# Will this change to a Trainium2 kernel pass its check?

The kernel runs 3 model parts in a row (internlm, longf, tinymoe) on the 8 cores of one Trainium2 chip. It is written with Tile and Bass and kept as a source tree under src/, which a build step joins into one file. The check builds it, runs it in the instruction-level simulator with the race detector on, and compares the outputs with a reference. The source before the change passes.

## The change

~~~diff
--- a/src/common/program.py
+++ b/src/common/program.py
@@ -11,6 +11,7 @@
         self.marks = Marks(tc)
         self.stream = Stream(tc, self.marks)
         self.flips = Banks(self.arena, [0, 1])
+        self.spread = Banks(self.arena, [2, 3, 4, 5])
         self.pairs = Banks(self.arena, [2, 3])
         self.wide = Banks(self.arena, [2, 3, 4, 5], width=2)
         self.turns = Banks(self.arena, [5, 4])
--- a/src/internlm/attention.py
+++ b/src/internlm/attention.py
@@ -30,12 +30,12 @@
     count = i + 1
     turned = plan.weightsT.take()
     for g, engine in enumerate(engines):
-        bank = k.turns.take("turn", [P, count, P], BF16)
+        bank = (k.flips if count == TILES else k.turns).take("turn", [P, count, P], BF16)
         flip(k.nc, bank, [plan.weighted[i][g][:, j, :] for j in range(count)], k.consts.ident)
         copy(k.nc, engine, turned[:, :count, g, :], bank[:])
     plan.weighted[i] = turned
 def mix_values(k, plan, i):
-    out = k.mixes.take("mix", [HEAD, QUERIES, P], F32)
+    out = (k.sums if i == TILES - 1 else k.mixes).take("mix", [HEAD, QUERIES, P], F32)
     chain(k.nc, out[:], [(plan.v[:, j, :], plan.weighted[i][:, j]) for j in range(i + 1)])
     plan.mixed[i] = plan.mix.take()
     copy(k.nc, "act", plan.mixed[i][:], out[:])
--- a/src/internlm/loads.py
+++ b/src/internlm/loads.py
@@ -13,7 +13,7 @@
         yield Load(tile, tile[:], k.ins[f"internlm_{name}"][rows, :].rearrange("(i p) e -> p i e", p=P))
 def first_loads(k, plan):
     x = [Load(plan.x[i], plan.x[i][:], k.ins["internlm_x"][i * P : (i + 1) * P, :]) for i in range(TILES)]
-    yield Load(plan.gain_raw, plan.gain_raw[:], k.ins["internlm_g_a"][:].rearrange("(p s) -> p s", s=STEPS), "scalar")
+    yield Load(plan.gain_row, plan.gain_row[:], k.ins["internlm_g_a"][:].unsqueeze(0), "scalar")
     yield x[0]
     yield from projection_loads(k, plan, 0, (1, 2))
     yield x[1]
--- a/src/internlm/plan.py
+++ b/src/internlm/plan.py
@@ -1,4 +1,4 @@
-from src.common.arena import A, C, D, Ring
+from src.common.arena import A, B, C, D, Ring
 from src.common.memory import GATHERED, WORK, WORK_END, X_OWN, Y_ALL
 from src.common.types import BF16, CORES, F32, P
 from src.internlm.config import (
@@ -42,16 +42,18 @@
         self.far = k.nc.dram_tensor("far", [CORES, P, PACK], BF16)
         self.first_xT = a.sbuf("first_xT", [P, STEPS, P], BF16, A + 8192, "attn1-attn2")
         self.near_part = s.ring("near_part", [P, READ], BF16, 2, "attn1-attn2")
-        self.far_part = Ring(a, "far_part", [P, CORES, BOTH], BF16, A + 28_672, 2, "proj1-attn2")
         self.junk = Ring(a, "junk", [P, WIDTH], BF16, A + 24_576, 1, "load-attn1")
+        self.xg = Ring(a, "xg", [P, WIDTH], BF16, A + 28_672, 2, "load-attn1")
+        self.gain = a.sbuf("gain", [P, WIDTH], BF16, B + 25_600, "load-attn1")
+        self.gain_row = a.sbuf("gain_row", [1, WIDTH], BF16, B + 29_696, "load")
+        self.far_part = Ring(a, "far_part", [P, CORES, BOTH], BF16, B + 25_600, 2, "proj1-attn2")
         s = k.area(WORK, WORK_END)
         self.angles = [
             [s.take(name, [P, len(part), HEAD // 2], BF16, "load-attn1") for name in ("cos", "sin")] for part in ANGLE_PARTS
         ]
-        self.gain_raw = s.take("gain_raw", [P, STEPS], BF16, "load")
-        self.gain = s.take("gain", [P, STEPS], F32, "load-attn1")
         self.root = s.take("root", [P, TILES], F32, "load-attn1")
         self.mean_square = s.take("mean_square", [P, TILES], F32, "load-attn1")
+        self.squares = s.take("squares", [P, 2], F32, "load-attn1")
         self.raw = s.ring("raw", [P, TURNED, HEAD], BF16, 1, "attn1")
         self.qk = s.ring("qk", [P, TURNED, HEAD], BF16, 1, "attn1")
         self.part = s.ring("part", [P, 2, TURNED, HEAD], BF16, 1, "attn1")
@@ -61,7 +63,7 @@
         self.weightsT = s.ring("weightsT", [P, TILES, QUERIES, P], BF16, 1, "attn1")
         self.small = s.ring("small", [P, 4, QUERIES], F32, 4, "attn1")
         self.mix = k.area(X_OWN, Y_ALL).ring("mix", [P, QUERIES, P], BF16, TILES, "attn1-attn2")
-        self.flipped, self.projected, self.raws, self.heads = {}, {}, {}, {}
+        self.scaled, self.flipped, self.projected, self.raws, self.heads = {}, {}, {}, {}, {}
         self.scores, self.scored, self.weighted, self.mixed = {}, {}, {}, {}
     def angles_of(self, i):
         part = next(n for n, tiles in enumerate(ANGLE_PARTS) if i in tiles)
--- a/src/internlm/tokens.py
+++ b/src/internlm/tokens.py
@@ -2,29 +2,36 @@
 from src.common.evac import copy
 from src.common.norms import inverse_root, mean_square
 from src.common.pe import flip
-from src.common.types import BF16, P
-from src.internlm.config import CHUNKS, EPS, FAR_COLUMNS, NEAR_COLUMNS, READ, STEPS, WIDTH, spot
+from src.common.types import ALU, BF16, F32, P
+from src.internlm.config import EPS, FAR_COLUMNS, NEAR_COLUMNS, READ, STEPS, WIDTH, spot
 HALF = STEPS // 2
-def widen_gain(k, plan):
-    k.nc.vector.tensor_copy(plan.gain[:], plan.gain_raw[:])
-def scale_weights(k, plan, chunk, weights):
-    size = STEPS // CHUNKS
-    for n in range(size):
-        gain = plan.gain[:, chunk * size + n : chunk * size + n + 1]
-        for w in weights:
-            rows = plan.w[chunk][w][:, n, :]
-            k.nc.vector.tensor_scalar_mul(rows, rows, gain)
+def spread_gain(k, plan):
+    size = WIDTH // 4
+    for n in range(4):
+        columns, bank = slice(n * size, (n + 1) * size), k.spread.take("gain", [P, size], F32)
+        k.nc.tensor.matmul(bank[:], lhsT=k.consts.row(0, 1, P), rhs=plan.gain_row[:, columns], start=True, stop=True)
+        copy(k.nc, ("dve", "act")[n % 2], plan.gain[:, columns], bank[:])
+def scale_tokens(k, plan, i):
+    plan.scaled[i] = plan.xg.take()
+    k.nc.vector.tensor_tensor(plan.scaled[i][:], plan.x[i][:], plan.gain[:], ALU.mult)
+def square_half(k, plan, i, half):
+    columns = slice(half * WIDTH // 2, (half + 1) * WIDTH // 2)
+    mean_square(k.nc, plan.squares[:, half : half + 1], plan.x[i][:, columns], WIDTH, plan.junk.take()[:, columns])
+def add_squares(k, plan, i, core):
+    k.nc.gpsimd.tensor_tensor(plan.mean_square[:, i : i + 1], plan.squares[:, 0:1], plan.squares[:, 1:2], ALU.add)
+    roots(k, plan, i, core)
 def statistics(k, plan, i, core):
-    one = slice(i, i + 1)
-    mean_square(k.nc, plan.mean_square[:, one], plan.x[i][:], WIDTH, plan.junk.take()[:])
-    inverse_root(k.nc, plan.root[:, one], plan.mean_square[:, one], EPS, k.consts.half[:])
+    mean_square(k.nc, plan.mean_square[:, i : i + 1], plan.x[i][:], WIDTH, plan.junk.take()[:])
+    roots(k, plan, i, core)
+def roots(k, plan, i, core):
+    inverse_root(k.nc, plan.root[:, i : i + 1], plan.mean_square[:, i : i + 1], EPS, k.consts.half[:])
     mine = plan.x_far[:, spot(i)]
     k.nc.gpsimd.tensor_copy(mine[:, :FAR_COLUMNS], plan.x[i][:, bass.ds(core * FAR_COLUMNS + READ, FAR_COLUMNS)])
     if i == 0:
         k.nc.gpsimd.tensor_copy(mine[:, FAR_COLUMNS:], plan.x[i][:, bass.ds(core * NEAR_COLUMNS, NEAR_COLUMNS)])
 def flip_tokens(k, plan, i):
     xT = plan.flipped[i] = plan.xT.take() if i else plan.first_xT
-    blocks = plan.x[i][:].rearrange("t (p s) -> t s p", s=STEPS)
+    blocks = plan.scaled[i][:].rearrange("t (p s) -> t s p", s=STEPS)
     for half, engine in enumerate(("dve", "act")):
         bank = k.flips.take("flip", [P, HALF, P], BF16)
         flip(k.nc, bank, [blocks[:, half * HALF + s, :] for s in range(HALF)], k.consts.ident)
--- a/src/schedule.py
+++ b/src/schedule.py
@@ -59,9 +59,11 @@
         return {
             "load_w_o": lambda: self.load(loads1.output_loads(k, p, self.core)),
             "stats": lambda i: tokens1.statistics(k, p, i, self.pool_core),
+            "square": lambda i, half: tokens1.square_half(k, p, i, half),
+            "add_squares": lambda i: tokens1.add_squares(k, p, i, self.pool_core),
             "flip": lambda i: tokens1.flip_tokens(k, p, i),
-            "widen_gains": lambda: tokens1.widen_gain(k, p),
-            "scale": lambda c, *weights: tokens1.scale_weights(k, p, c, weights),
+            "spread_gain": lambda: tokens1.spread_gain(k, p),
+            "scale": lambda i: tokens1.scale_tokens(k, p, i),
             "kv": kv,
             "q": q,
             "raise_heads": lambda i: qkv1.scale_heads(k, p, i),
--- a/src/score.py
+++ b/src/score.py
@@ -6,8 +6,10 @@
 def step(name):
     return lambda *numbers, after=None: Step(name, numbers, after)
 stats = step("stats")
+square = step("square")
+add_squares = step("add_squares")
 flip = step("flip")
-widen_gains = step("widen_gains")
+spread_gain = step("spread_gain")
 score = step("score")
 scale = step("scale")
 load_w_o = step("load_w_o")
@@ -72,33 +74,35 @@
 load_lift = step("load_lift")
 load_lower = step("load_lower")
 INTERNLM = (
-    wake(36), widen_gains(), flip(0), stats(0), scale(0, 1, 2), load_w_o(), load_biases(), load_rows(), load_lift(0, 0),
-    kv(0, 0), flip(1), stats(1), scale(1, 1, 2), kv(0, 1), raise_key(), turn_key(), load_heads(),
-    kv(1, 0), kv(1, 1), flip_key(), flip(2), stats(2), scale(0, 0), q(1, 0), scale(1, 0), q(1, 1), raise_heads(1), turn(1), kv(2, 0),
+    spread_gain(), wake(20), scale(0), flip(0), stats(0), load_w_o(), load_biases(), load_rows(), load_lift(1, 0),
+    kv(0, 0), scale(1), flip(1), stats(1), kv(0, 1), raise_key(), turn_key(), scale(2), load_heads(),
+    kv(1, 0), kv(1, 1), flip_key(), flip(2), stats(2), q(1, 0), q(1, 1), scale(3), raise_heads(1), turn(1), kv(2, 0),
     flip(3), stats(3), kv(2, 1), flip_heads(1), q(2, 0), score(1), begin_weights(1), q(2, 1), raise_heads(2), end_weights(1), turn(2),
-    kv(3, 0), late_consts(), near_consts(), kv(3, 1), flip_weights(1), q(3, 0), flip_heads(2), mix(1), q(3, 1), raise_heads(3),
-    score(2), begin_weights(2), turn(3), near_part(1, "act", "act"), q(0, 0), flip_heads(3), end_weights(2), score(3),
-    flip_weights(2, "act", "act"), begin_weights(3), mix(2), q(0, 1), end_weights(3), flip_weights(3), near_part(2), mix(3), wake(5),
-    near_part(3), raise_query(), turn_query(),
+    kv(3, 0), late_consts(), kv(3, 1), flip_weights(1), scale(4), q(3, 0), flip_heads(2), mix(1), q(3, 1), raise_heads(3),
+    score(2), begin_weights(2), turn(3), near_part(1, "act", "act"), square(4, 0), flip(4), flip_heads(3), end_weights(2), score(3), near_consts(),
+    flip_weights(2, "act", "act"), begin_weights(3), kv(4, 0), mix(2), kv(4, 1), end_weights(3), flip_weights(3), near_part(2), square(4, 1), add_squares(4), mix(3), q(4, 0),
+    near_part(3), q(4, 1), raise_heads(4), turn(4),
 )
 CROSSING = (
-    near_sum(1), flip(4), near_sum(2), near_sum(3), mark_sent(1), load_lift(0, 1, after=1), load_lower(0),
-    stats(4), flip2(0), project2(0), flip2(1), flip_heads2(0), project2(1), flip_heads2(1), flip2(2), project2(2), flip_heads2(2),
+    near_sum(1), wake(8), near_sum(2), wake(8), near_sum(3), mark_sent(1), load_lift(1, 1, after=1), load_lift(0, 1),
+    flip_heads(4), score(4), flip2(0), begin_weights(4), project2(0), flip2(1), flip_heads2(0), project2(1), flip_heads2(1), flip2(2),
+    project2(2), flip_heads2(2),
 )
 LONGF = (
-    near_attend(0), near_attend(1), near(0), kv(4, 0), near_attend(2), near_attend(3), mark_sent(2), load_lift(1, after=2), load_small(),
-    kv(4, 1), q(4, 0), q(4, 1), flip_rows(), flip_query(), raise_heads(4), score(0), begin_weights(0),
-    near(1), turn(4), end_weights(0), near(2), far_part(1, "act"), near(3), near(4), near(5), near(6),
-    flip_weights(0), flip_heads(4), mix(0), score(4), begin_weights(4),
-    near(7), mark_sent(3), load_lift(2, 1, after=3), load_lift(2, 0), end_weights(4), flip_weights(4), wake(8), mix(4), widen_gain(),
+    near_attend(0), near_attend(1), end_weights(4), near(0), flip_weights(4), near_attend(2), mix(4), near_attend(3), mark_sent(2),
+    load_lift(0, 0, after=2), load_lower(0), load_small(),
+    near_part(4), q(0, 0), q(0, 1), flip_rows(), raise_query(), turn_query(), weigh2(0),
+    near(1), flip_query(), near(2), far_part(1, "act"), near(3), near(4), wake(4), near(5), near(6), near_sum(4),
+    weigh2(1), score(0), wake(8),
+    near(7), mark_sent(3), load_lift(2, 1, after=3), load_lift(2, 0), begin_weights(0), far_part(2), end_weights(0), flip2(3), project2(3),
+    flip_weights(0), flip_heads2(3), mix(0), far_part(3), widen_gain(),
 )
 TINYMOE = (
-    flip3(), near_part(4), lift(0, 0), scales(), lift(0, 1), far_part(2), factors(), lift(0, 2), lift(0, 3),
-    load_lift(3), near_sum(4), gate(0), weigh2(0), lift(1, 0), flip_weights2(0), far_part(3), lift(1, 1), mix2(0), weigh2(1),
-    lift(1, 2), flip_weights2(1), far_part(4), lift(1, 3), mix2(1), gate(1), flip2(3), far_part(0), load_lower(1), project2(3), lift(2, 0),
-    flip_heads2(3), lift(2, 1), load_own(), links(0), weigh2(2), weigh2(3), lift(2, 2), flip_weights2(2), lift(2, 3), flip_weights2(3),
-    mix2(2), mix2(3), own(0), load_lower(2), spread_norm(0), gate(2), spread_norm(1), lower(0), load_lift(4), load_lower(3), far_sum(1), far_sum(2), far_sum(3),
-    lower(1), far_sum(4), far_sum(0), own(1), load_lower(4), own(2), expert(3), own_lift(0), own_lift(1), own_lift(2),
+    flip3(), flip_weights2(0), mix2(0), weigh2(2), flip_weights2(1), lift(0, 0), mix2(1), lift(0, 1), far_part(4), far_part(0), load_own(), links(0),
+    flip_weights2(2), weigh2(3), mix2(2), lift(0, 2), lift(0, 3), flip_weights2(3), mix2(3), own(0), load_lower(1), load_lift(3),
+    load_lower(2), lift(1, 0), scales(), far_sum(1), lift(1, 1), lift(1, 2), factors(), gate(0), lift(1, 3), gate(1), far_sum(2),
+    spread_norm(0), spread_norm(1), lower(0), far_sum(3), lift(2, 0), lift(2, 1), own(1), lift(2, 2), lift(2, 3), own(2), mark_sent(6),
+    load_lift(4, after=6), load_lower(3), load_lower(4), far_sum(4), gate(2), lower(1), far_sum(0), expert(3), own_lift(0), own_lift(1), own_lift(2),
     own_lower(0), own_lower(1), own_lower(2), own(3), own_lower(3), own_lower(4), own_lower(5), own(4), links(1), send_far(),
     store_near(1, 2, 3, 4), expert(4), own(5), store_far(), lower(4), finish(0), own(6), own(7), finish(1), finish(2),
 )
--- a/src/tinymoe/plan.py
+++ b/src/tinymoe/plan.py
@@ -4,11 +4,11 @@
 from src.tinymoe.config import COLUMNS, EXPERTS, HIDDEN, HIDDEN_STEPS, SOURCE_WIDTH, STEPS, TOKENS, WIDTH
 MATRIX = 12_288
 PLACES = (
+    (A, "crit2-moe", A + 2 * MATRIX, "attn2-moe"),
     (B, "load-moe", B + 2 * MATRIX, "crit2-moe"),
-    (A, "crit2-moe", A + 2 * MATRIX, "crit2-moe"),
     (C + MATRIX, "ffn2-moe", C, "moe"),
+    (A, "moe2", A + 2 * MATRIX, "moe2"),
     (B, "moe2", B + 2 * MATRIX, "moe2"),
-    (A, "moe2", A + 2 * MATRIX, "moe2"),
 )
 class Plan:
     def __init__(self, k):
~~~

## Review

The diff moves the gain from the weights (scale_weights) to the tokens (scale_tokens), and flip_tokens then reads plan.scaled. Which lines of src name scale_weights, widen_gain, plan.gain, the scale step, the xT ring and the flipped map?

~~~text
$ grep -rnE 'scale_weights|widen_gain|plan\.gain|"scale"|\bscale\(|flipped|first_xT|plan\.root|plan\.w\[|\.junk|far_part' src
src/tinymoe/tokens.py:17:        scaled(k.nc, engine, plan.hT[:, n, :], plan.yT[:, n % SOURCE_STEPS, :], plan.gain[:, n // 2, n % 2 : n % 2 + 1])
src/tinymoe/tokens.py:34:    nc.vector.tensor_copy(plan.root[:], root[:])
src/tinymoe/experts.py:19:    nc.vector.tensor_tensor(gated[:], sums[0][:], plan.root[:].unsqueeze(1).to_broadcast(wide), ALU.mult)
src/tinymoe/loads.py:6:    yield Load(plan.gain_raw, plan.gain_raw[:], k.ins["tinymoe_g_m"][:].rearrange("(s p b) -> p s b", p=P, b=2), "gpsimd")
src/tinymoe/pipeline.py:16:            (self.scaled, 2): [*banks, plan.root, plan.factor],
src/tinymoe/pipeline.py:28:        root, factor = (t.unsqueeze(1).to_broadcast(WIDE) for t in (plan.root[:], plan.factor[:, x, :]))
src/score.py:10:widen_gains = step("widen_gains")
src/score.py:12:scale = step("scale")
src/score.py:32:far_part = step("far_part")
src/score.py:64:widen_gain = step("widen_gain")
src/score.py:75:    wake(36), widen_gains(), flip(0), stats(0), scale(0, 1, 2), load_w_o(), load_biases(), load_rows(), load_lift(0, 0),
src/score.py:76:    kv(0, 0), flip(1), stats(1), scale(1, 1, 2), kv(0, 1), raise_key(), turn_key(), load_heads(),
src/score.py:77:    kv(1, 0), kv(1, 1), flip_key(), flip(2), stats(2), scale(0, 0), q(1, 0), scale(1, 0), q(1, 1), raise_heads(1), turn(1), kv(2, 0),
src/score.py:91:    near(1), turn(4), end_weights(0), near(2), far_part(1, "act"), near(3), near(4), near(5), near(6),
src/score.py:93:    near(7), mark_sent(3), load_lift(2, 1, after=3), load_lift(2, 0), end_weights(4), flip_weights(4), wake(8), mix(4), widen_gain(),
src/score.py:96:    flip3(), near_part(4), lift(0, 0), scales(), lift(0, 1), far_part(2), factors(), lift(0, 2), lift(0, 3),
src/score.py:97:    load_lift(3), near_sum(4), gate(0), weigh2(0), lift(1, 0), flip_weights2(0), far_part(3), lift(1, 1), mix2(0), weigh2(1),
src/score.py:98:    lift(1, 2), flip_weights2(1), far_part(4), lift(1, 3), mix2(1), gate(1), flip2(3), far_part(0), load_lower(1), project2(3), lift(2, 0),
src/schedule.py:47:        arrivals = (*one.near_parts.values(), *one.y_near.values(), *one.far_parts, two.near_mix_all, two.near_parts, two.near_out_rows)
src/schedule.py:63:            "widen_gains": lambda: tokens1.widen_gain(k, p),
src/schedule.py:64:            "scale": lambda c, *weights: tokens1.scale_weights(k, p, c, weights),
src/schedule.py:84:            "far_part": lambda i, *engines: output1.far_part(k, self.link, p, i, engines or ("act", "dve")),
src/schedule.py:180:            "widen_gain": lambda: k.nc.scalar.copy(p.gain[:], p.gain_raw[:]),
src/internlm/tokens.py:8:def widen_gain(k, plan):
src/internlm/tokens.py:9:    k.nc.vector.tensor_copy(plan.gain[:], plan.gain_raw[:])
src/internlm/tokens.py:10:def scale_weights(k, plan, chunk, weights):
src/internlm/tokens.py:13:        gain = plan.gain[:, chunk * size + n : chunk * size + n + 1]
src/internlm/tokens.py:15:            rows = plan.w[chunk][w][:, n, :]
src/internlm/tokens.py:19:    mean_square(k.nc, plan.mean_square[:, one], plan.x[i][:], WIDTH, plan.junk.take()[:])
src/internlm/tokens.py:20:    inverse_root(k.nc, plan.root[:, one], plan.mean_square[:, one], EPS, k.consts.half[:])
src/internlm/tokens.py:26:    xT = plan.flipped[i] = plan.xT.take() if i else plan.first_xT
src/internlm/output.py:31:def far_part(k, link, plan, i, engines=("act", "dve")):
src/internlm/output.py:32:    part, n = plan.far_part.take(), 0
src/internlm/output.py:39:    link.scatter(plan.far_parts[i][:], part, "R t S c -> S t R c")
src/internlm/output.py:42:    add_parts(k.nc, out, plan.far_parts[i][:])
src/internlm/plan.py:34:        self.far_parts = [s.take("far_parts", [P, CORES, FAR_COLUMNS if i else BOTH], BF16, "load-crit2") for i in tiles]
src/internlm/plan.py:43:        self.first_xT = a.sbuf("first_xT", [P, STEPS, P], BF16, A + 8192, "attn1-attn2")
src/internlm/plan.py:45:        self.far_part = Ring(a, "far_part", [P, CORES, BOTH], BF16, A + 28_672, 2, "proj1-attn2")
src/internlm/plan.py:46:        self.junk = Ring(a, "junk", [P, WIDTH], BF16, A + 24_576, 1, "load-attn1")
src/internlm/plan.py:64:        self.flipped, self.projected, self.raws, self.heads = {}, {}, {}, {}
(49 lines in all)
~~~

The grep gave widen_gain and scale_weights in src/internlm/tokens.py, and src/internlm/plan.py lines 43 to 46 for first_xT, far_part and junk by offset from A. What offsets, sizes and lives does the whole internlm plan give the tiles that lie beside xg, gain and gain_row?

~~~text
$ cat -n src/internlm/plan.py | sed -n '1,72p'
1	from src.common.arena import A, C, D, Ring
2	from src.common.memory import GATHERED, WORK, WORK_END, X_OWN, Y_ALL
3	from src.common.types import BF16, CORES, F32, P
4	from src.internlm.config import (
5	    ANGLE_PARTS,
6	    BOTH,
7	    CHUNKS,
8	    FAR_COLUMNS,
9	    HEAD,
10	    OWN,
11	    PACK,
12	    QUERIES,
13	    READ,
14	    ROWS,
15	    STEPS,
16	    TILES,
17	    TURNED,
18	    WEIGHTS,
19	    WIDTH,
20	)
21	class Plan:
22	    def __init__(self, k):
23	        a = k.arena
24	        tiles = range(TILES)
25	        self.x = [a.sbuf("x", [P, WIDTH], BF16, C + 4096 * i, "load-attn2" if i == TILES - 1 else "load-attn1") for i in tiles]
26	        s, self.w = k.area(C + 20_480, C + 36_864), [[None] * len(WEIGHTS) for _ in range(CHUNKS)]
27	        for w in (1, 2, 0):
28	            for c in range(CHUNKS):
29	                name, width = WEIGHTS[w]
30	                self.w[c][w] = s.take(name, [P, STEPS // CHUNKS, width], BF16, "load-attn2")
31	        self.xT = Ring(a, "xT", [P, STEPS, P], BF16, A, 2, "attn1")
32	        s = k.area(GATHERED, D + 36_864)
33	        self.near_parts = {i: s.take("near_parts", [P, READ], BF16, "load-attn2") for i in tiles if i}
34	        self.far_parts = [s.take("far_parts", [P, CORES, FAR_COLUMNS if i else BOTH], BF16, "load-crit2") for i in tiles]
35	        self.w_o = s.take("w_o", [P, QUERIES, WIDTH], BF16, "load-crit2")
36	        s = k.area(Y_ALL, Y_ALL + 20_480)
37	        self.y_near = {i: s.take("y_near", [P, READ], BF16, "load-attn2") for i in tiles if i}
38	        self.y_rows = {i: s.take("y_rows", [ROWS, READ], BF16, "attn1-ffn2") for i in tiles if i}
39	        self.x_rows = s.take("x_rows", [OWN, READ], BF16, "load-attn2")
40	        self.x_far = s.take("x_far", [P, PACK], BF16, "load-moe")
41	        self.y_far = s.take("y_far", [P, PACK], BF16, "crit2-moe")
42	        self.far = k.nc.dram_tensor("far", [CORES, P, PACK], BF16)
43	        self.first_xT = a.sbuf("first_xT", [P, STEPS, P], BF16, A + 8192, "attn1-attn2")
44	        self.near_part = s.ring("near_part", [P, READ], BF16, 2, "attn1-attn2")
45	        self.far_part = Ring(a, "far_part", [P, CORES, BOTH], BF16, A + 28_672, 2, "proj1-attn2")
46	        self.junk = Ring(a, "junk", [P, WIDTH], BF16, A + 24_576, 1, "load-attn1")
47	        s = k.area(WORK, WORK_END)
48	        self.angles = [
49	            [s.take(name, [P, len(part), HEAD // 2], BF16, "load-attn1") for name in ("cos", "sin")] for part in ANGLE_PARTS
50	        ]
51	        self.gain_raw = s.take("gain_raw", [P, STEPS], BF16, "load")
52	        self.gain = s.take("gain", [P, STEPS], F32, "load-attn1")
53	        self.root = s.take("root", [P, TILES], F32, "load-attn1")
54	        self.mean_square = s.take("mean_square", [P, TILES], F32, "load-attn1")
55	        self.raw = s.ring("raw", [P, TURNED, HEAD], BF16, 1, "attn1")
56	        self.qk = s.ring("qk", [P, TURNED, HEAD], BF16, 1, "attn1")
57	        self.part = s.ring("part", [P, 2, TURNED, HEAD], BF16, 1, "attn1")
58	        self.qkT = s.take("qkT", [P, TILES, TURNED, P], BF16, "attn1")
59	        self.v = s.take("v", [P, TILES, HEAD], BF16, "attn1")
60	        self.weights = s.ring("weights", [P, TILES, P], BF16, 2, "attn1")
61	        self.weightsT = s.ring("weightsT", [P, TILES, QUERIES, P], BF16, 1, "attn1")
62	        self.small = s.ring("small", [P, 4, QUERIES], F32, 4, "attn1")
63	        self.mix = k.area(X_OWN, Y_ALL).ring("mix", [P, QUERIES, P], BF16, TILES, "attn1-attn2")
64	        self.flipped, self.projected, self.raws, self.heads = {}, {}, {}, {}
65	        self.scores, self.scored, self.weighted, self.mixed = {}, {}, {}, {}
66	    def angles_of(self, i):
67	        part = next(n for n, tiles in enumerate(ANGLE_PARTS) if i in tiles)
68	        return [t[:, i - ANGLE_PARTS[part][0], :] for t in self.angles[part]]
~~~

Lines 43 to 46 place junk at A + 24576 and first_xT at A + 8192, with lives written as phase names. Hazards to follow: SBUF overlap of gain, gain_row, xg and far_part with the other tenants of A and B; banks 2 to 5 shared by spread; ring slots. Which definitions in src/common hand out the arena's bytes and banks and order their owners?

~~~text
$ grep -rnE 'def |class |PHASES|tile_|wait|release|raise|^[A-Z]+ ?=|Semaphore' src/common
src/common/first.py:3:NODE = 128
src/common/first.py:4:def arms(tc, *engines):
src/common/first.py:7:def route(arm):
src/common/first.py:10:def send(tc, handle, sem, pairs):
src/common/first.py:14:            handle.wait_entry_barrier(synchronizes=[landing(0) for landing, _ in pairs])
src/common/first.py:21:def on_first(tc, store):
src/common/first.py:25:def collect(tc, handle, received, store, *queues):
src/common/first.py:29:                handle.wait_inc(sem, gain, acquire=landings)
src/common/arena.py:3:SLOT = 36_864
src/common/arena.py:5:SMALL = 4 * SLOT
src/common/arena.py:6:END = 212_800
src/common/arena.py:7:BANK = 2048
src/common/arena.py:8:PHASES = ("load", "attn1", "proj1", "attn2", "crit2", "ffn2", "moe", "moe2", "out")
src/common/arena.py:9:def size_of(shape, dtype):
src/common/arena.py:11:class Arena:
src/common/arena.py:12:    def __init__(self, tc, stack):
src/common/arena.py:17:    def fresh(self, name):
src/common/arena.py:20:    def claim(self, name, at, size, life):
src/common/arena.py:21:        first, last = (PHASES.index(x) for x in (life.split("-") * 2)[:2])
src/common/arena.py:27:    def put(self, name, shape, dtype, at):
src/common/arena.py:30:    def sbuf(self, name, shape, dtype, at, life):
src/common/arena.py:33:    def psum(self, name, shape, dtype, bank):
src/common/arena.py:37:class Area:
src/common/arena.py:38:    def __init__(self, arena, start, end):
src/common/arena.py:40:    def _room(self, name, shape, dtype, count=1):
src/common/arena.py:45:    def take(self, name, shape, dtype, life):
src/common/arena.py:47:    def ring(self, name, shape, dtype, count, life):
src/common/arena.py:49:class Banks:
src/common/arena.py:50:    def __init__(self, arena, banks, width=1):
src/common/arena.py:52:    def take(self, name, shape, dtype):
src/common/arena.py:56:class Ring:
src/common/arena.py:57:    def __init__(self, arena, name, shape, dtype, at, count, life):
src/common/arena.py:61:    def take(self):
src/common/stream.py:5:class Load:
src/common/stream.py:10:class Stream:
src/common/stream.py:11:    def __init__(self, tc, marks, ring=12, soft=3):
src/common/stream.py:15:    def load(self, loads, mark=None):
src/common/stream.py:19:            with self.tc.tile_critical(name=f"load_{self.count}", done={(sem, 16): [load.tile] for sem, load in group}):
src/common/order.py:1:class Marks:
src/common/order.py:2:    def __init__(self, tc):
(99 lines in all)
~~~

The list shows claim, put, Area, Banks and Ring in src/common/arena.py with nine phases. How does claim reject an overlap, and does a later tile at the same bytes or bank get a fixed address?

~~~text
$ cat -n src/common/arena.py | sed -n '1,68p'
1	from math import prod
2	from src.common.types import BYTES
3	SLOT = 36_864
4	A, B, C, D = (n * SLOT for n in range(4))
5	SMALL = 4 * SLOT
6	END = 212_800
7	BANK = 2048
8	PHASES = ("load", "attn1", "proj1", "attn2", "crit2", "ffn2", "moe", "moe2", "out")
9	def size_of(shape, dtype):
10	    return -(-prod(shape[1:]) * BYTES[dtype] // 32) * 32
11	class Arena:
12	    def __init__(self, tc, stack):
13	        self.pool = stack.enter_context(tc.sbuf_pool(name="arena", bufs=1))
14	        self.banks = stack.enter_context(tc.psum_pool(name="banks", bufs=1))
15	        self.spots = []
16	        self.count = 0
17	    def fresh(self, name):
18	        self.count += 1
19	        return f"{name}_{self.count}"
20	    def claim(self, name, at, size, life):
21	        first, last = (PHASES.index(x) for x in (life.split("-") * 2)[:2])
22	        assert at % 32 == 0 and at + size <= END, (name, at, size)
23	        for other, lo, hi, since, until in self.spots:
24	            clash = at < hi and lo < at + size and first <= until and since <= last
25	            assert not clash, f"{name} and {other} share bytes"
26	        self.spots.append((name, at, at + size, first, last))
27	    def put(self, name, shape, dtype, at):
28	        label = self.fresh(name)
29	        return self.pool.tile(list(shape), dtype, name=label, tag=label, offset=at)
30	    def sbuf(self, name, shape, dtype, at, life):
31	        self.claim(name, at, size_of(shape, dtype), life)
32	        return self.put(name, shape, dtype, at)
33	    def psum(self, name, shape, dtype, bank):
34	        assert bank + -(-prod(shape[1:]) * BYTES[dtype] // BANK) <= 8, name
35	        label = self.fresh(name)
36	        return self.banks.tile(list(shape), dtype, name=label, tag=label, offset=bank * BANK)
37	class Area:
38	    def __init__(self, arena, start, end):
39	        self.arena, self.at, self.end = arena, start, end
40	    def _room(self, name, shape, dtype, count=1):
41	        at = self.at
42	        self.at += size_of(shape, dtype) * count
43	        assert self.at <= self.end, f"{name} ends at {self.at}, past {self.end}"
44	        return at
45	    def take(self, name, shape, dtype, life):
46	        return self.arena.sbuf(name, shape, dtype, self._room(name, shape, dtype), life)
47	    def ring(self, name, shape, dtype, count, life):
48	        return Ring(self.arena, name, shape, dtype, self._room(name, shape, dtype, count), count, life)
49	class Banks:
50	    def __init__(self, arena, banks, width=1):
51	        self.arena, self.places, self.turn = arena, banks[::width], 0
52	    def take(self, name, shape, dtype):
53	        bank = self.places[self.turn % len(self.places)]
54	        self.turn += 1
55	        return self.arena.psum(name, shape, dtype, bank)
56	class Ring:
57	    def __init__(self, arena, name, shape, dtype, at, count, life):
58	        self.arena, self.name, self.shape, self.dtype, self.at, self.count, self.turn = arena, name, list(shape), dtype, at, count, 0
59	        self.size = size_of(shape, dtype)
60	        arena.claim(name, at, self.size * count, life)
61	    def take(self):
62	        at = self.at + self.size * (self.turn % self.count)
63	        self.turn += 1
64	        return self.arena.put(self.name, self.shape, self.dtype, at)
~~~

The same list shows nothing of the step table that the diff edits in src/schedule.py. Which function stands behind the INTERNLM steps, kv and q among them?

~~~text
$ cat -n src/schedule.py | sed -n '20,99p'
20	from src.tinymoe import experts as experts3
21	from src.tinymoe import loads as loads3
22	from src.tinymoe import output as output3
23	from src.tinymoe import tokens as tokens3
24	from src.tinymoe.pipeline import Pipeline
25	from src.tinymoe.plan import Plan as Plan3
26	LATER_SENDS = 8
27	class Schedule:
28	    def __init__(self, k):
29	        self.k = k
30	        self.one, self.two, self.three = Plan1(k), Plan2(k), Plan3(k)
31	        self.links = ExitStack()
32	        self.link = self.mark = None
33	        self.steps = self.internlm() | self.longf() | self.tinymoe()
34	    def connect(self, outs, sends, stream=None, spare=0):
35	        self.links.close()
36	        self.link = self.links.enter_context(exchange(self.k.tc, outs, sends, stream, spare))
37	    def play(self, steps):
38	        for step in steps:
39	            self.mark = step.after
40	            self.steps[step.name](*step.numbers)
41	    def load(self, loads):
42	        self.k.stream.load(loads, self.mark)
43	    def begin(self):
44	        self.load(loads1.first_loads(self.k, self.one))
45	        self.core, self.pool_core = self.k.nc.sync.partition_id(), self.k.nc.gpsimd.partition_id()
46	        one, two = self.one, self.two
47	        arrivals = (*one.near_parts.values(), *one.y_near.values(), *one.far_parts, two.near_mix_all, two.near_parts, two.near_out_rows)
48	        self.connect([t[:] for t in arrivals], len(arrivals), spare=LATER_SENDS)
49	    def internlm(self):
50	        k, p = self.k, self.one
51	        def kv(i, c):
52	            if c == 0:
53	                qkv1.open_bank(k, p, i)
54	            qkv1.project(k, p, i, c, (1, 2), c == 0, (i, c) == (0, 1))
55	        def q(i, c):
56	            if (i, c) == (0, 0):
57	                qkv1.open_bank(k, p, i)
58	            qkv1.project(k, p, i, c, (0,), (i, c) == (0, 0), c == 1)
59	        return {
60	            "load_w_o": lambda: self.load(loads1.output_loads(k, p, self.core)),
61	            "stats": lambda i: tokens1.statistics(k, p, i, self.pool_core),
62	            "flip": lambda i: tokens1.flip_tokens(k, p, i),
63	            "widen_gains": lambda: tokens1.widen_gain(k, p),
64	            "scale": lambda c, *weights: tokens1.scale_weights(k, p, c, weights),
65	            "kv": kv,
66	            "q": q,
67	            "raise_heads": lambda i: qkv1.scale_heads(k, p, i),
68	            "raise_key": lambda: qkv1.scale_heads(k, p, 0, qkv1.KEY),
69	            "raise_query": lambda: qkv1.scale_heads(k, p, 0, qkv1.QUERY),
70	            "turn": lambda i: qkv1.turn_heads(k, p, i),
71	            "turn_key": lambda: qkv1.turn_heads(k, p, 0, qkv1.KEY),
72	            "turn_query": lambda: qkv1.turn_heads(k, p, 0, qkv1.QUERY),
73	            "flip_key": lambda: qkv1.flip_heads(k, p, 0, qkv1.KEY),
74	            "flip_query": lambda: qkv1.flip_heads(k, p, 0, qkv1.QUERY),
75	            "flip_heads": lambda i: qkv1.flip_heads(k, p, i),
76	            "weigh": lambda i: attention1.weigh(k, p, i),
77	            "begin_weights": lambda i: attention1.begin_weights(k, p, i),
78	            "end_weights": lambda i: attention1.end_weights(k, p, i),
79	            "flip_weights": lambda i, *engines: attention1.flip_weights(k, p, i, engines or ("dve", "act")),
80	            "score": lambda i: attention1.score_heads(k, p, i),
81	            "mix": lambda i: attention1.mix_values(k, p, i),
82	            "near_part": lambda i, *engines: output1.near_part(k, self.link, p, i, engines or ("act", "dve")),
83	            "near_sum": lambda i: output1.near_sum(k, self.link, p, i),
84	            "far_part": lambda i, *engines: output1.far_part(k, self.link, p, i, engines or ("act", "dve")),
85	            "far_sum": lambda i: output1.far_sum(k, p, i),
86	            "send_far": lambda: output1.send_far(self.link, p),
87	            "store_near": lambda *tiles: output1.store_near(k, p, tiles),
88	            "store_far": lambda: output1.store_far(k, self.link, p),
89	        }
90	    def longf(self):
91	        k, p = self.k, self.two
92	        def own_links():
93	            self.connect([t[:] for t in (p.mix_all, p.midT_all, *p.parts)], 4, "own")
94	        def last_links():
95	            self.connect([p.midT_all[:], self.three.parts[:], self.three.y_all[:], self.one.far[:, :, :]], 4, "last")
96	        group = attention2.near_group()
97	        tile = attention2.tile_group
98	        near_steps = (
99	            lambda: near.begin_projection(k, p, self.one),
~~~

Arena.claim rejects lives that clash in bytes and phases, and put gives each Ring or Area take a new tile at a fixed offset; src/schedule.py lines 51 to 72 map kv, q, raise_heads and turn to qkv1. What do those functions read, among them plan.root, the flipped tile and the opened bank?

~~~text
$ cat -n src/internlm/qkv.py | sed -n '1,70p'
1	from src.common.evac import copy, scaled
2	from src.common.pe import flip
3	from src.common.types import ALU, BF16, F32, P
4	from src.internlm.config import CHUNKS, HEAD, QKV, QUERIES, STEPS, TURNED, WEIGHTS
5	QUERY, KEY = range(QUERIES), range(QUERIES, TURNED)
6	SIZE = STEPS // CHUNKS
7	def spot(weight):
8	    at = sum(width for _, width in WEIGHTS[:weight])
9	    return slice(at, at + WEIGHTS[weight][1])
10	def open_bank(k, plan, i):
11	    plan.projected[i] = k.heads.take("qkv", [P, QKV], F32)
12	def project(k, plan, i, chunk, weights, start, stop):
13	    out, xT = plan.projected[i], plan.flipped[i]
14	    for n in range(SIZE):
15	        for w in weights:
16	            first, last = (n, w) == (0, weights[0]), (n, w) == (SIZE - 1, weights[-1])
17	            rhs = plan.w[chunk][w][:, n, :]
18	            lhsT = xT[:, chunk * SIZE + n, :]
19	            k.nc.tensor.matmul(out[:, spot(w)], lhsT=lhsT, rhs=rhs, start=start and first, stop=stop and last, skip_group_check=True)
20	def scale_heads(k, plan, i, heads=range(TURNED)):
21	    some, root, qkv = slice(heads[0], heads[-1] + 1), plan.root[:, i : i + 1], plan.projected[i]
22	    raw = plan.raws[i] = plan.raw.take()
23	    wide = qkv[:, heads[0] * HEAD : (heads[-1] + 1) * HEAD]
24	    scaled(k.nc, "act", raw[:, some].rearrange("t h e -> t (h e)"), wide, root)
25	    if heads[-1] == KEY[0]:
26	        scaled(k.nc, "act", plan.v[:, i, :], qkv[:, TURNED * HEAD :], root)
27	def turn_heads(k, plan, i, heads=range(TURNED)):
28	    nc, count, some = k.nc, len(heads), slice(heads[0], heads[-1] + 1)
29	    raw, part, qk = plan.raws[i], plan.part.take(), plan.qk.take()
30	    views = (raw[:, some], part[:, 0, some], part[:, 1, some], qk[:, some])
31	    pairs, straight, crossed, out = (t.rearrange("t h (two e) -> t h two e", two=2) for t in views)
32	    cos, sin = plan.angles_of(i)
33	    cos = cos.unsqueeze(1).unsqueeze(1).to_broadcast([P, count, 2, HEAD // 2])
34	    sin = sin.unsqueeze(1).to_broadcast([P, count, HEAD // 2])
35	    nc.vector.tensor_tensor(straight, pairs, cos, ALU.mult)
36	    for half in range(2):
37	        nc.vector.tensor_tensor(crossed[:, :, half, :], pairs[:, :, 1 - half, :], sin, ALU.mult)
38	    for half, op in enumerate((ALU.subtract, ALU.add)):
39	        nc.vector.tensor_tensor(out[:, :, half, :], straight[:, :, half, :], crossed[:, :, half, :], op)
40	    plan.heads[i] = qk
41	def flip_heads(k, plan, i, heads=range(TURNED)):
42	    bank = k.flips.take("flip", [P, len(heads), P], BF16)
43	    flip(k.nc, bank, [plan.heads[i][:, h, :] for h in heads], k.consts.ident)
44	    copy(k.nc, "dve", plan.qkT[:, i, heads[0] : heads[-1] + 1], bank[:])
~~~

Still open from the diff are the half-width mean_square, the shared banks behind flips, sums, mixes and turns, and consts.row. Which lines of src define mean_square, inverse_root, copy, flip, chain and the Banks, and which take from sums, mixes, turns, wide, pairs or flips?

~~~text
$ grep -rnE 'Banks\(|def (mean_square|inverse_root|copy|flip|chain|row|wake|scaled)\b|\.(sums|mixes|turns|wide|pairs|flips|spread|heads)\.take|def output_loads' src
src/tinymoe/tokens.py:10:        bank, mine = k.flips.take("flip", [P, SOURCE_STEPS // 2, TOKENS], BF16), range(b, SOURCE_STEPS, 2)
src/tinymoe/tokens.py:21:    total = k.sums.take("squares", [TOKENS, 1], F32)
src/tinymoe/tokens.py:32:    root = k.sums.take("root", [P, TOKENS], F32)
src/tinymoe/tokens.py:35:    factor = k.sums.take("factor", [P, EXPERTS, TOKENS], F32)
src/schedule.py:129:            "wake": lambda n: keep_warm(k.nc, k.flips.take("warm", [P, P], F32)[:], k.consts.ident[:], n),
src/internlm/tokens.py:29:        bank = k.flips.take("flip", [P, HALF, P], BF16)
src/internlm/output.py:22:        bank = k.flips.take("sums", [ROWS, READ // 2], F32)
src/internlm/attention.py:33:        bank = k.turns.take("turn", [P, count, P], BF16)
src/internlm/attention.py:38:    out = k.mixes.take("mix", [HEAD, QUERIES, P], F32)
src/internlm/loads.py:27:def output_loads(k, plan, core):
src/internlm/qkv.py:11:    plan.projected[i] = k.heads.take("qkv", [P, QKV], F32)
src/internlm/qkv.py:42:    bank = k.flips.take("flip", [P, len(heads), P], BF16)
src/common/evac.py:2:def copy(nc, engine, out, src):
src/common/evac.py:7:def scaled(nc, engine, out, src, scale):
src/common/consts.py:39:    def row(self, which, rows, width, matrix=None):
src/common/pe.py:3:def chain(nc, out, pairs, start=True, stop=True):
src/common/pe.py:8:def flip(nc, out, blocks, ident):
src/common/program.py:13:        self.flips = Banks(self.arena, [0, 1])
src/common/program.py:14:        self.pairs = Banks(self.arena, [2, 3])
src/common/program.py:15:        self.wide = Banks(self.arena, [2, 3, 4, 5], width=2)
src/common/program.py:16:        self.turns = Banks(self.arena, [5, 4])
src/common/program.py:17:        self.mixes = Banks(self.arena, [5])
src/common/program.py:18:        self.heads = Banks(self.arena, [7, 6])
src/common/program.py:19:        self.parts = Banks(self.arena, [4, 5])
src/common/program.py:20:        self.far = Banks(self.arena, [6, 7])
src/common/program.py:21:        self.near = Banks(self.arena, [2, 3])
src/common/program.py:22:        self.scores = Banks(self.arena, [4, 5, 0, 1, 0, 1, 0, 1, 0, 1])
src/common/program.py:23:        self.sums = Banks(self.arena, [6, 7])
src/common/program.py:24:        self.lifts = Banks(self.arena, [2, 3, 4, 5])
src/common/program.py:25:        self.lone = Banks(self.arena, [0])
src/common/program.py:26:        self.own = Banks(self.arena, [0, 4, 5])
src/common/norms.py:2:def mean_square(nc, out, row, width, junk):
src/common/norms.py:4:def inverse_root(nc, out, value, eps, half):
src/longf/params.py:8:    bank = k.flips.take("flip", [P, BLOCKS, 8], BF16)
src/longf/tokens.py:9:    bank = k.flips.take("flip", [P, STEPS, P], BF16)
src/longf/near.py:41:        bank = k.flips.take("flip", [P, STEPS // 2, NEAR], BF16)
src/longf/near.py:48:    bank = k.sums.take("near_hidden", [P, HIDDEN_STEPS, NEAR], F32)
src/longf/own.py:28:    out = k.sums.take("spread", [P, HALF], F32)
src/longf/attention.py:44:        bank = k.flips.take("flip", [P, len(group.keys), group.count], BF16)
src/longf/attention.py:51:    sums = k.sums.take("mix2", [P, group.count], F32)
(42 lines in all)
~~~

qkv.py lines 11 to 26 show projected tiles in the heads banks (7, 6) and raise_heads reading plan.root; program.py line 22 shows scores going over banks 4, 5, 0, 1, and flips use 0, 1. Hazard: near_consts now follows score(3), and flip2(0) follows score(4), before begin_weights. Which banks do score, begin_weights and end_weights take and read?

~~~text
$ cat -n src/internlm/attention.py | sed -n '1,42p'
1	from src.common.evac import copy
2	from src.common.pe import chain, flip
3	from src.common.softmax import exponents, normalize
4	from src.common.types import BF16, F32, P
5	from src.internlm.config import HEAD, QUERIES, SCALE, TILES
6	BANK_TILES = 4
7	def score(k, plan, i, g):
8	    ring = (k.pairs if i else k.parts) if i < BANK_TILES else k.wide
9	    out = ring.take("score", [P, i + 1, P], F32)
10	    query, keys = plan.qkT[:, i, g, :], plan.qkT[:, :, QUERIES, :]
11	    for first in range(0, i + 1, BANK_TILES):
12	        last = min(first + BANK_TILES, i + 1)
13	        k.nc.tensor.matmul(out[:, first:last, :], lhsT=query, rhs=keys[:, first:last, :], start=True, stop=last <= i)
14	    chain(k.nc, out[:, i, :], [(k.consts.ident[:], k.consts.upto[:])], start=False)
15	    return out
16	def score_heads(k, plan, i):
17	    plan.scores[i] = [score(k, plan, i, g)[:].rearrange("t j r -> t (j r)") for g in range(QUERIES)]
18	def begin_weights(k, plan, i):
19	    tiles = plan.weighted[i] = [plan.weights.take() for _ in range(QUERIES)]
20	    flat = [t[:].rearrange("t j r -> t (j r)")[:, : (i + 1) * P] for t in tiles]
21	    plan.scored[i] = flat, plan.small.take()[:]
22	    exponents(k.nc, flat, plan.scores[i], SCALE, plan.scored[i][1])
23	def end_weights(k, plan, i):
24	    normalize(k.nc, *plan.scored[i])
25	def weigh(k, plan, i):
26	    score_heads(k, plan, i)
27	    begin_weights(k, plan, i)
28	    end_weights(k, plan, i)
29	def flip_weights(k, plan, i, engines=("dve", "act")):
30	    count = i + 1
31	    turned = plan.weightsT.take()
32	    for g, engine in enumerate(engines):
33	        bank = k.turns.take("turn", [P, count, P], BF16)
34	        flip(k.nc, bank, [plan.weighted[i][g][:, j, :] for j in range(count)], k.consts.ident)
35	        copy(k.nc, engine, turned[:, :count, g, :], bank[:])
36	    plan.weighted[i] = turned
37	def mix_values(k, plan, i):
38	    out = k.mixes.take("mix", [HEAD, QUERIES, P], F32)
39	    chain(k.nc, out[:], [(plan.v[:, j, :], plan.weighted[i][:, j]) for j in range(i + 1)])
40	    plan.mixed[i] = plan.mix.take()
41	    copy(k.nc, "act", plan.mixed[i][:], out[:])
~~~

The earlier looks did not show what near_consts, flip2, late_consts and near_attend run, nor the width handling of mean_square. Which lines of schedule.py, longf and common name them?

~~~text
$ grep -rnE '"(near_consts|late_consts|flip2|project2|near_attend|flip_heads2|flip_rows|weigh2|begin_weights2|load_lift|load_lower|load_small|mark_sent|flip_query|widen_gain|spread_norm|scales|factors|near|links)"|scores\.take|flip_params|^TILES|^QUERIES|^WIDTH|^STEPS|^CHUNKS|^BOTH|^FAR_COLUMNS|^NEAR_COLUMNS' src
src/tinymoe/config.py:2:WIDTH = 1536
src/tinymoe/config.py:6:STEPS = WIDTH // 128
src/tinymoe/plan.py:32:        self.scales = d.take("scales", [TOKENS, 2, TOKENS], BF16, "moe")
src/score.py:24:flip_query = step("flip_query")
src/score.py:37:late_consts = step("late_consts")
src/score.py:38:near_consts = step("near_consts")
src/score.py:39:flip2 = step("flip2")
src/score.py:40:project2 = step("project2")
src/score.py:41:flip_heads2 = step("flip_heads2")
src/score.py:42:links = step("links")
src/score.py:44:weigh2 = step("weigh2")
src/score.py:47:near_attend = step("near_attend")
src/score.py:48:near = step("near")
src/score.py:52:spread_norm = step("spread_norm")
src/score.py:54:mark_sent = step("mark_sent")
src/score.py:61:load_small = step("load_small")
src/score.py:62:flip_rows = step("flip_rows")
src/score.py:63:scales = step("scales")
src/score.py:64:widen_gain = step("widen_gain")
src/score.py:66:factors = step("factors")
src/score.py:72:load_lift = step("load_lift")
src/score.py:73:load_lower = step("load_lower")
src/schedule.py:74:            "flip_query": lambda: qkv1.flip_heads(k, p, 0, qkv1.QUERY),
src/schedule.py:126:            "mark_sent": lambda n: k.marks.pass_by(k.nc.gpsimd, n),
src/schedule.py:128:            "late_consts": lambda: k.consts.late(),
src/schedule.py:131:            "near_consts": lambda: near.constants(k, p),
src/schedule.py:132:            "flip_rows": lambda: params2.flip_rows(k, p),
src/schedule.py:133:            "spread_norm": lambda n: own.spread_norm(k, p, n),
src/schedule.py:134:            "flip2": lambda j: tokens2.flip_tokens(k, p, self.one, j),
src/schedule.py:135:            "project2": lambda j: qkv2.project(k, p, j),
src/schedule.py:136:            "flip_heads2": lambda j: qkv2.flip_heads(k, p, j),
src/schedule.py:137:            "links": lambda n: (own_links, last_links)[n](),
src/schedule.py:142:            "weigh2": lambda j: attention2.weigh(k, p, tile(j)),
src/schedule.py:145:            "near_attend": lambda n: near_attention[n](),
src/schedule.py:146:            "near": lambda n: near_steps[n](),
src/schedule.py:177:            "load_small": lambda: self.load(loads3.small_loads(k, p)),
src/schedule.py:178:            "load_lift": lambda x, *which: self.load(loads3.lift_loads(k, p, x, which or (0, 1))),
src/schedule.py:179:            "load_lower": lambda x: self.load(loads3.lower_loads(k, p, x)),
src/schedule.py:180:            "widen_gain": lambda: k.nc.scalar.copy(p.gain[:], p.gain_raw[:]),
src/schedule.py:182:            "scales": lambda: tokens3.scales(k, p),
(53 lines in all)
~~~

attention.py lines 7 to 10 correct the reading: score(3) holds pairs 2, 3, score(4) wide 2 to 5, score(0) parts 4, 5, so flips cannot hit them; near_consts after score(3) and near(7) after score(0) stay open. The previous look did not print their banks. Which other lines take banks 2 to 7, claim A or B, or pass marks?

~~~text
$ grep -rnE '[( ,][AB]( \+|,) |\.(parts|near|far|lone|own|lifts|scores)\.take|def constants|accum_out|def row|pass_by|self\.mark|marks\.|near_steps|def .*lift_loads|PLACES' src
src/tinymoe/experts.py:5:    return [k.lifts.take("lift", [P, HIDDEN_STEPS, TOKENS], F32) for _ in range(count)]
src/tinymoe/plan.py:1:from src.common.arena import A, B, C, D
src/tinymoe/plan.py:6:PLACES = (
src/tinymoe/plan.py:7:    (B, "load-moe", B + 2 * MATRIX, "crit2-moe"),
src/tinymoe/plan.py:8:    (A, "crit2-moe", A + 2 * MATRIX, "crit2-moe"),
src/tinymoe/plan.py:10:    (B, "moe2", B + 2 * MATRIX, "moe2"),
src/tinymoe/plan.py:11:    (A, "moe2", A + 2 * MATRIX, "moe2"),
src/tinymoe/plan.py:17:        for lift, lift_life, lower, lower_life in PLACES:
src/tinymoe/loads.py:12:def lift_loads(k, plan, x, which):
src/schedule.py:32:        self.link = self.mark = None
src/schedule.py:39:            self.mark = step.after
src/schedule.py:42:        self.k.stream.load(loads, self.mark)
src/schedule.py:98:        near_steps = (
src/schedule.py:125:            "mark": lambda n: k.marks.pass_by(k.nc.tensor, n),
src/schedule.py:126:            "mark_sent": lambda n: k.marks.pass_by(k.nc.gpsimd, n),
src/schedule.py:127:            "hold_sends": lambda n: k.marks.hold_sends(n),
src/schedule.py:146:            "near": lambda n: near_steps[n](),
src/internlm/plan.py:1:from src.common.arena import A, C, D, Ring
src/internlm/plan.py:31:        self.xT = Ring(a, "xT", [P, STEPS, P], BF16, A, 2, "attn1")
src/internlm/plan.py:43:        self.first_xT = a.sbuf("first_xT", [P, STEPS, P], BF16, A + 8192, "attn1-attn2")
src/internlm/plan.py:45:        self.far_part = Ring(a, "far_part", [P, CORES, BOTH], BF16, A + 28_672, 2, "proj1-attn2")
src/internlm/plan.py:46:        self.junk = Ring(a, "junk", [P, WIDTH], BF16, A + 24_576, 1, "load-attn1")
src/common/arena.py:4:A, B, C, D = (n * SLOT for n in range(4))
src/common/stream.py:12:        self.tc, self.nc, self.marks, self.count = tc, tc.nc, marks, 0
src/common/stream.py:21:                    self.marks.hold(getattr(self.nc, group[0][1].queue), mark)
src/common/order.py:4:    def pass_by(self, engine, n):
src/common/consts.py:39:    def row(self, which, rows, width, matrix=None):
src/common/program.py:11:        self.marks = Marks(tc)
src/common/program.py:12:        self.stream = Stream(tc, self.marks)
src/common/softmax.py:7:        nc.scalar.activation(weights[n], score, FN.Exp, bias=bias, scale=scale, accum_out=total)
src/common/norms.py:3:    nc.scalar.activation(junk, row, FN.Square, scale=width**-0.5, accum_out=out)
src/common/norms.py:7:def row_stats(nc, out, pieces, scratch):
src/longf/tokens.py:5:def rows_of(before, j):
src/longf/near.py:11:def constants(k, plan):
src/longf/near.py:21:    return [k.near.take(name, [count, HALF], F32) for _ in range(2)]
src/longf/own.py:10:    out = k.lone.take("out2", [P, HALF], F32)
src/longf/own.py:19:    bank = k.lone.take("flip", [P, BLOCKS, P], BF16)
src/longf/own.py:34:    bank = k.own.take("hidden2", [P, TOKENS], F32)
src/longf/own.py:38:    bank = k.own.take("down2", [P, TOKENS], F32)
src/longf/own.py:53:    bank = k.lone.take("rows", [P, BLOCKS, P], F32)
(42 lines in all)
~~~

The capped list gave norms.py line 3 (scale by width, accum_out) and no A or B claims printed in longf; two of 42 lines are unseen. Open: k.consts.row in spread_gain, the new mark 6, and queue blocking by load_lift(0, 0) before q(0, 0). What do Marks, Stream and consts.row do in src/common?

~~~text
$ grep -rnE 'sem\b|sems|hold|passed|wait|inc\(|mark\b|matrix|upto|ones|memset|self\.half|(gpsimd|vector|scalar)\.(tensor|activation|pow|mul|copy)|WORK|def late|queue' src/common
src/common/first.py:10:def send(tc, handle, sem, pairs):
src/common/first.py:14:            handle.wait_entry_barrier(synchronizes=[landing(0) for landing, _ in pairs])
src/common/first.py:18:            handle.remote_dma(landing(rank), src, remote_sem=sem, pid=first.pnc, routing_id=first.rid, dma_engine_mask=mask)
src/common/first.py:25:def collect(tc, handle, received, store, *queues):
src/common/first.py:26:    for rank, _ in arms(tc, ENGINE.Pool, *queues):
src/common/first.py:28:            for sem, gain, landings in received:
src/common/first.py:29:                handle.wait_inc(sem, gain, acquire=landings)
src/common/stream.py:9:    queue: str = "sync"
src/common/stream.py:15:    def load(self, loads, mark=None):
src/common/stream.py:17:            group = [(next(self.soft if load.queue == "gpsimd" else self.hard), load) for load in group]
src/common/stream.py:19:            with self.tc.tile_critical(name=f"load_{self.count}", done={(sem, 16): [load.tile] for sem, load in group}):
src/common/stream.py:20:                if mark is not None:
src/common/stream.py:21:                    self.marks.hold(getattr(self.nc, group[0][1].queue), mark)
src/common/stream.py:22:                for sem, load in group:
src/common/stream.py:23:                    getattr(self.nc, load.queue).dma_start(out=load.out, in_=load.src).then_inc(sem, 16)
src/common/order.py:3:        self.tc, self.sems = tc, {}
src/common/order.py:5:        self.sems[n] = self.tc.alloc_semaphore(f"mark_{n}")
src/common/order.py:6:        engine.nop().then_inc(self.sems[n], 1)
src/common/order.py:7:    def hold(self, queue, n):
src/common/order.py:8:        queue.wait_ge(self.sems[n], 1)
src/common/order.py:9:    def hold_sends(self, n):
src/common/order.py:10:        with self.tc.tile_critical(name=f"hold_{n}", done={}):
src/common/order.py:11:            self.hold(self.tc.nc.gpsimd, n)
src/common/evac.py:4:        nc.scalar.copy(out, src)
src/common/evac.py:6:        nc.vector.tensor_copy(out, src)
src/common/evac.py:9:        nc.scalar.activation(out, src, FN.Copy, scale=scale)
src/common/evac.py:11:        nc.vector.tensor_scalar_mul(out, src, scale)
src/common/consts.py:14:        self.upto = area.take("upto", [P, P], BF16, "load-out")
src/common/consts.py:16:        self.half = area.take("half", [P, 1], F32, "load-out")
src/common/consts.py:19:        nc.gpsimd.memset(self.ident[:], 1.0)
src/common/consts.py:21:        nc.gpsimd.memset(self.upto[:], 0.0)
src/common/consts.py:22:        keep(nc, self.upto[:], -1, ALU.is_ge, 0, 1, MASKED)
src/common/consts.py:23:        nc.gpsimd.memset(self.half[:], -0.5)
src/common/consts.py:24:        nc.gpsimd.memset(self.eighth[:], 1.0 / CORES)
src/common/consts.py:26:    def late(self):
src/common/consts.py:27:        self.nc.gpsimd.memset(self.one[:], 1.0)
src/common/consts.py:28:        self.nc.gpsimd.memset(self.owned[:], 0.0)
src/common/consts.py:30:        self.nc.gpsimd.memset(self.since[:], 0.0)
src/common/consts.py:39:    def row(self, which, rows, width, matrix=None):
src/common/consts.py:40:        return (matrix or self.ident)[0:rows, which : which + 1].to_broadcast([rows, width])
(73 lines in all)
~~~

order.py lines 5 and 8 give each mark its own semaphore; consts.py lines 19 and 40 make row(0, 1, P) from ident, and norms.py line 3 was seen. inverse_root was not shown. Open: the new attn2 life at A + 24576, far_part at B + 25600, near_consts and near(7) against score banks. Which areas and banks does longf claim?

~~~text
$ grep -rnE 'import .*\b[ABCD]\b|\b[AB]\b|area\(|SLOT|k\.(parts|turns|wide|pairs|near|scores|far|mixes|lifts|heads)\b|def (constants|begin|project)|in_order|-attn2"' src/longf
src/longf/near.py:11:def constants(k, plan):
src/longf/near.py:21:    return [k.near.take(name, [count, HALF], F32) for _ in range(2)]
src/longf/near.py:25:def begin_projection(k, plan, before):
src/longf/near.py:55:def begin_lower(k, plan):
src/longf/plan.py:1:from src.common.arena import D
src/longf/plan.py:8:        s = k.area(WEIGHTS2, X_OWN)
src/longf/plan.py:9:        self.w_qkv = s.take("w2_qkv", [P, STEPS, QKV], BF16, "load-attn2")
src/longf/plan.py:13:        s = k.area(BIASES, WORK)
src/longf/plan.py:20:        s = k.area(EARLY, LATE)
src/longf/plan.py:27:        s = k.area(WORK, WORK_END - 1760)
src/longf/plan.py:33:        s = k.area(LATE, LATE + 4096)
src/longf/plan.py:39:        s = k.area(LATE + 4096, LATE + 8192)
src/longf/plan.py:43:        s = k.area(D + 3520, D + 8192)
src/longf/plan.py:48:        s = k.area(D + 1536, D + 3520)
src/longf/plan.py:51:        s = k.area(WORK_END - 1760, WORK_END - 128)
src/longf/plan.py:54:        s = k.area(X_OWN, Y_ALL)
src/longf/plan.py:57:        s = k.area(WEIGHTS2, WEIGHTS2 + 4608)
src/longf/plan.py:61:        s = k.area(WEIGHTS2 + 4608, WEIGHTS2 + 13_824)
src/longf/plan.py:63:        s = k.area(GATHERED, GATHERED + 6144)
src/longf/plan.py:65:        s = k.area(D + 34_816, D + 36_864)
src/longf/plan.py:68:        s = k.area(D + 28_672, D + 36_864)
src/longf/own.py:9:def project(k, plan):
src/longf/attention.py:23:    out = k.scores.take("score2", [group.count, width], F32)
src/longf/qkv.py:6:def project(k, plan, j):
~~~

The longf lines print no claim from A or B, and near.py takes banks 2 and 3 at line 21, not 4 or 5. Still open are the bank of near_part(4) between near(0) and near(1), the banks of near_consts, whose body was not read, load semaphore reuse, and inverse_root.

## Verdict

1. The gain moves from the weights to the tokens. flip_tokens reads scaled; statistics and square_half still square unscaled x. qkv.py 20-26 multiplies by root. The steps stats(0) to stats(3) and add_squares(4) precede their raise steps, so root is written before it is read.
2. norms.py line 3 scales by width and accumulates; both halves pass WIDTH, so their sum is the mean square. consts.py lines 19 and 40 give spread_gain a row from ident, set early.
3. Memory: arena.py lines 20-26 reject clashing lives. The xg and junk lives end at attn1, before attn2 at A + 24576; far_part starts at proj1, after gain. The longf lines show no A or B claim.
4. Banks: score(4) holds 2 to 5 until begin_weights(4), with flip2(0) between them on flips 0, 1. Tile 4's projection takes bank 7 and query 0 bank 6, by program.py line 18. mix(4) takes sums after raise_heads(4).
5. The heaviest risk is load_lift(0, 0) before q(0, 0), and load_lower(4) before lower(1). The old order likewise put load_lift(1) at A before kv(4, 1) read xT; that closes nothing by itself, but a wait likely orders it. No cycle was found; order.py line 5 gives mark 6 its own semaphore.
6. Open: near_part(4) and near_consts banks, stream semaphore reuse, inverse_root. These are weighed as likely harmless.

Forecast: passes.

## The check

~~~text
tile_stack_internlm_longf_tinymoe.py: 40 modules, 1579 lines
Relative error of output 0 in the simulator: 4.048e-03
Relative error of output 1 in the simulator: 7.063e-03
Relative error of output 2 in the simulator: 8.037e-03
1 passed
~~~

## What the pass rests on

The run printed 1 passed with three small errors, so the open items did no harm in this run; their reasons remain unread. The change rests on add_squares(4) before raise_heads(4), since qkv.py line 21 reads one root column. Which lines of src/score.py in the changed tree set that order, and does any other step produce tile 4's root?

~~~text
$ grep -rnE 'square|stats\(|raise_heads\(|raise_query|turn\(4\)' src/score.py
9:square = step("square")
10:add_squares = step("add_squares")
20:raise_query = step("raise_query")
77:    spread_gain(), wake(20), scale(0), flip(0), stats(0), load_w_o(), load_biases(), load_rows(), load_lift(1, 0),
78:    kv(0, 0), scale(1), flip(1), stats(1), kv(0, 1), raise_key(), turn_key(), scale(2), load_heads(),
79:    kv(1, 0), kv(1, 1), flip_key(), flip(2), stats(2), q(1, 0), q(1, 1), scale(3), raise_heads(1), turn(1), kv(2, 0),
80:    flip(3), stats(3), kv(2, 1), flip_heads(1), q(2, 0), score(1), begin_weights(1), q(2, 1), raise_heads(2), end_weights(1), turn(2),
81:    kv(3, 0), late_consts(), kv(3, 1), flip_weights(1), scale(4), q(3, 0), flip_heads(2), mix(1), q(3, 1), raise_heads(3),
82:    score(2), begin_weights(2), turn(3), near_part(1, "act", "act"), square(4, 0), flip(4), flip_heads(3), end_weights(2), score(3), near_consts(),
83:    flip_weights(2, "act", "act"), begin_weights(3), kv(4, 0), mix(2), kv(4, 1), end_weights(3), flip_weights(3), near_part(2), square(4, 1), add_squares(4), mix(3), q(4, 0),
84:    near_part(3), q(4, 1), raise_heads(4), turn(4),
94:    near_part(4), q(0, 0), q(0, 1), flip_rows(), raise_query(), turn_query(), weigh2(0),
~~~

Whether an unwritten column of root would be caught, and at the build or in the run, has not been shown. Which lines of the library mention the uninitialized check?

~~~text
$ grep -rnE 'uninitialized|potentially conflicting|never written|unwritten' lib/concourse
(library or docs, not printed)
~~~

src/score.py lines 83 and 84 show add_squares(4) ahead of raise_heads(4), and no stats(4) step in the list. The library stub bass_interp_rust.pyi, lines 453 to 462, says that reads of unwritten bytes raise by default. With add_squares(4) placed after turn(4), does the read of root's fifth column stop the run?

The place of add_squares(4) before raise_heads(4) guards the read of root column 4. The change replaces statistics for tile 4 by two square_half steps and add_squares, and pulls raise_heads(4) forward into INTERNLM. scale_heads passes plan.root[:, 4:5] as the scale on act. With add_squares(4) after turn(4) the column has no earlier writer for a dependency to point at, so activation should read bytes of root that nothing wrote, and the uninitialized check should raise in the run.

~~~diff
--- a/src/score.py
+++ b/src/score.py
@@ -80,8 +80,8 @@
     flip(3), stats(3), kv(2, 1), flip_heads(1), q(2, 0), score(1), begin_weights(1), q(2, 1), raise_heads(2), end_weights(1), turn(2),
     kv(3, 0), late_consts(), kv(3, 1), flip_weights(1), scale(4), q(3, 0), flip_heads(2), mix(1), q(3, 1), raise_heads(3),
     score(2), begin_weights(2), turn(3), near_part(1, "act", "act"), square(4, 0), flip(4), flip_heads(3), end_weights(2), score(3), near_consts(),
-    flip_weights(2, "act", "act"), begin_weights(3), kv(4, 0), mix(2), kv(4, 1), end_weights(3), flip_weights(3), near_part(2), square(4, 1), add_squares(4), mix(3), q(4, 0),
-    near_part(3), q(4, 1), raise_heads(4), turn(4),
+    flip_weights(2, "act", "act"), begin_weights(3), kv(4, 0), mix(2), kv(4, 1), end_weights(3), flip_weights(3), near_part(2), square(4, 1), mix(3), q(4, 0),
+    near_part(3), q(4, 1), raise_heads(4), turn(4), add_squares(4),
 )
 CROSSING = (
     near_sum(1), wake(8), near_sum(2), wake(8), near_sum(3), mark_sent(1), load_lift(1, 1, after=1), load_lift(0, 1),
~~~

The build likely succeeds, and the run should stop in raise_heads(4) at scaled on act, qkv.py line 24, with an uninitialized read of the root tile: a bad read, with no race or deadlock.

~~~text
tile_stack_internlm_longf_tinymoe.py: 40 modules, 1579 lines
E   concourse.bass_interp.WorkerFailure: Worker process crashed during simulation: 2 (exit code 1)
E   Worker 2 raised RuntimeError: Attempt to read data for sbuf tensor root_47_157 (id: 52) accessed memory that's uninitialized [len(self.mem_ids) = 239]
E   caused by RuntimeError: in instruction I-985: OpDebugInfo(OpDebugInfoData { op_name: None, tensorizer_id: None, filename: Some("tile_stack_internlm_longf_tinymoe.py"), lineno: Some(715), bass_funcname: Some("common_evac__scaled"), kernel_name: Some("test_tile_stack_internlm_longf_tinymoe:timed_kernel"), 
1 failed
~~~

## Why

In src/internlm/tokens.py the changed kernel scales the tokens by the gain, while square_half and statistics still read the unscaled plan.x. For tile 4, two square_half steps and add_squares replace statistics, and src/score.py places add_squares(4) before raise_heads(4), where scale_heads in src/internlm/qkv.py takes column 4 of plan.root as its scale. The changed kernel passed. With only add_squares(4) moved after turn(4), worker 2, which is core 1, raised an uninitialized read of the root tile in common_evac__scaled. The runs isolate that order alone; they do not isolate the new memory places, the banks, or the load order, such as load_lift(0, 0) ahead of q(0, 0). The kernel held where the step writing tile 4's root stood before raise_heads(4), and failed where it stood after it.

Read before the verdict: src/internlm/plan.py:1-72, src/common/arena.py:1-68, src/schedule.py:20-99, src/internlm/qkv.py:1-70, src/internlm/attention.py:1-42.
